# Will this change to a Trainium2 kernel pass its check?

The kernel runs 3 model parts in a row (eva02, sana, gemma270) on the 8 cores of one Trainium2 chip. It is written with Tile and Bass and kept as a source tree under src/, which a build step joins into one file. The check builds it, runs it in the instruction-level simulator with the race detector on, and compares the outputs with a reference. The source before the change passes.

## The change

~~~diff
--- a/src/common/exchange.py
+++ b/src/common/exchange.py
@@ -58,6 +58,23 @@
         self.sent[name] = (here, ENGINES, None)
         m.named.append(whole)
         return there
+    def probe(self, name, *after):
+        m, g = self.m, self.m.nc.gpsimd
+        scratch = m.nc.dram_tensor(f"probes_{name}", [1024, 2], FP32)[:, :]
+        if not hasattr(self, "pl"):
+            self.pl = m.tc.alloc_semaphore("probe_here")
+            self.pn = 0
+        sems = [m.tc.alloc_semaphore(f"probe_{name}_{r}") for r in range(1, 8)]
+        m.pool.wait(*after)
+        for arm in g.switch_core_id(n=ARMS):
+            rank = arm.logical % CORES
+            if rank:
+                g.remote_dma(scratch[rank * 128 : (rank + 1) * 128, :], m.const["zero"][:, 0:2], sems[rank - 1], self.pl, *route_to_first(arm.logical))
+            else:
+                g.sem_inc(self.pl, ENGINES)
+        self.pn += ENGINES
+        self.sent["probe"] = (self.pl, self.pn, None)
+        m.named.append(scratch)
     def await_at_first(self, there, whole):
         m, s = self.m, self.m.nc.sync
         total = (CORES - 1) * ENGINES
--- a/src/eva02/ffn.py
+++ b/src/eva02/ffn.py
@@ -50,6 +50,7 @@
         if c == C.HID_CHUNKS - 1:
             share_moments(m, L, g, last)
     m.stream.hold("s_v1", L.peer_half_at[1])
+    m.exchange.probe("gateup", last)
 def share_moments(m, L, g, last):
     mine, theirs = C.OWN_RECORDS[g], C.OWN_RECORDS[1 - g]
     L.half_at = getattr(L, "half_at", []) + [last]
--- a/src/eva02/project.py
+++ b/src/eva02/project.py
@@ -33,4 +33,5 @@
     L.z_read = m.pe.so_far
     peer = m.exchange.to_peer("zT", L.zT[1], L.zT[0], [own[3], own[7]])
     L.zT_at = [own, [peer] * C.KT]
+    m.exchange.probe("znorm", own[7])
 
--- a/src/gemma270/layer.py
+++ b/src/gemma270/layer.py
@@ -7,7 +7,9 @@
     qkv.rotate(m, L)
     next(tail)
     last_y1()
+    m.exchange.probe("q", L.q_at)
     attend.all_scores(m, L, lambda: qkv.factors(m, L))
+    m.exchange.probe("scores", L.s_at)
     m.preload("Exp")
 def from_scores(m, L):
     qkv.project_v(m, L)
@@ -17,6 +19,7 @@
     attend.values(m, L)
 def rest(m, L):
     project.project(m, L)
+    m.exchange.probe("xm", L.mix_at)
     ffn.norm(m, L)
     m.preload("Gelu_apprx_tanh")
     ffn.gate_up(m, L)
--- a/src/sana/layer.py
+++ b/src/sana/layer.py
@@ -3,13 +3,16 @@
 def to_state(m, L, cols, rows, y0_at, beside_norm, beside_state):
     qkv.begin(m, rows, ("k", 2), ("v", 0))
     back = beside_norm()
+    m.exchange.probe("y0", *[at for _, at in y0_at])
     norm_in.turned(m, L, cols, y0_at)
     back()
     m.dve.mark(m.nc.vector.memset(L.part, 0.0))
     qkv.keys(m, L, rows)
     qkv.values(m, L, rows)
     qkv.state(m, L)
-    mix.total(m, L, mix.trade(m, L))
+    got = mix.trade(m, L)
+    m.exchange.probe("state", L.part_at)
+    mix.total(m, L, got)
     qkv.queries(m, L, cols)
     beside_state()
 def from_state(m, L, cols, rows, beside_norm):
@@ -19,11 +22,13 @@
     project.project(m, L)
     back = beside_norm()
     project.turned(m, L, cols)
+    m.exchange.probe("h2", L.h2T_at[8])
     m.stream.hold("s_down3", L.peer_at)
     m.preload("Gelu_apprx_tanh")
     back()
     ffn.up(m, L, cols)
     m.preload("Sqrt")
+    m.exchange.probe("up", L.hidT_at[1][C.HID_KT - 1])
     L.sums = sums = pair.Sums(m, "s_part", L.part_peer, L.sent)
     rounded = []
     for c, (lane, (a, b)) in enumerate(zip((m.act, m.dve, m.act), C.SPANS)):
~~~

## Review

The diff adds a method probe to src/common/exchange.py that sends to a DRAM scratch, increments a new semaphore and writes self.sent["probe"]. This read asks what the existing methods of that file do with self.sent, with semaphores and with the remote sends beside the new method.

~~~text
$ cat -n src/common/exchange.py | sed -n '1,80p'
1	from concourse.replica_groups import get_cc_xor_peer_info, get_hbm_peer
2	from src.common.arena import FP32, WIDTH
3	ARMS, CORES = 128, 8
4	ENGINES = 8
5	def route_to_first(logical):
6	    peer = get_cc_xor_peer_info(logical, logical % CORES)
7	    mask, kept = peer.peer_dma_mask, 0
8	    for bit in range(16):
9	        if mask >> bit & 1 and kept.bit_count() < ENGINES:
10	            kept |= 1 << bit
11	    assert kept.bit_count() == ENGINES
12	    return peer.peer_pid, peer.peer_routing_id, kept
13	class Exchange:
14	    PAIR_ENGINES = 16
15	    def __init__(self, m):
16	        self.m = m
17	        self.at = 0
18	        self.sent = {}
19	    def box(self, name, shape, dtype):
20	        n = WIDTH[dtype]
21	        for d in shape[1:]:
22	            n *= d
23	        t = self.m.sbuf.place(name, shape, dtype, "mail", self.at)
24	        self.at += -(-n // 32) * 32
25	        return t
26	    def semaphores(self, name):
27	        return self.m.tc.alloc_semaphore(f"{name}_there"), self.m.tc.alloc_semaphore(f"{name}_here")
28	    def spread(self, name, out, in_, after, **pattern):
29	        m = self.m
30	        there, here = self.semaphores(name)
31	        m.pool.wait(*after)
32	        m.nc.gpsimd.remote_dma_broadcast_einops(out, in_, remote_sem=there, local_sem=here, **pattern)
33	        self.sent[name] = (here, m.nc.gpsimd.remote_dma_broadcast_local_sem_inc, None)
34	        return (there, 16, None)
35	    def hello(self, after):
36	        out = self.box("hello", [128, 8, 2], FP32)
37	        return self.spread("hello", out, self.m.const["zero"][:, 0:2], [after], repeat="R p c -> S p R c")
38	    def to_peer(self, name, out, in_, after):
39	        m, g = self.m, self.m.nc.gpsimd
40	        there, here = self.semaphores(name)
41	        m.pool.wait(*after)
42	        for arm in g.switch_core_id(n=ARMS):
43	            peer = get_hbm_peer(arm.pa)
44	            assert peer.peer_dma_mask.bit_count() == self.PAIR_ENGINES
45	            g.remote_dma(out, in_, there, here, peer.peer_pid, peer.peer_routing_id, peer.peer_dma_mask)
46	        self.sent[name] = (here, self.PAIR_ENGINES, None)
47	        return (there, self.PAIR_ENGINES, None)
48	    def to_first(self, name, whole, in_, after):
49	        m, g = self.m, self.m.nc.gpsimd
50	        there, here = self.semaphores(name)
51	        m.pool.wait(*after)
52	        for arm in g.switch_core_id(n=ARMS):
53	            rank = arm.logical % CORES
54	            if rank:
55	                g.remote_dma(whole[rank * 128 : (rank + 1) * 128, :], in_, there, here, *route_to_first(arm.logical))
56	            else:
57	                g.sem_inc(here, ENGINES)
58	        self.sent[name] = (here, ENGINES, None)
59	        m.named.append(whole)
60	        return there
61	    def await_at_first(self, there, whole):
62	        m, s = self.m, self.m.nc.sync
63	        total = (CORES - 1) * ENGINES
64	        s.wait_ge(there, (m.pid == 0) * total)
65	        s.clobber_nop([s.lower_ap(whole)])
66	        m.also[m.sp.mark(s.nop())] = [whole]
67	    def pass_after(self, mark, whole):
68	        m, s = self.m, self.m.nc.sync
69	        m.sp.wait(mark)
70	        s.keepalive_nop([s.lower_ap(whole)])
71	        m.also[m.sp.mark(s.nop())] = [whole]
72	    def settle(self, *arrivals):
73	        self.m.pool.wait(*self.sent.values(), *arrivals)
~~~

Lines 48 to 66 show to_first with one there semaphore, which await_at_first awaits; probe takes seven remote semaphores per name, and they have no waiter here. Hazards opened: semaphores running out, arrivals at core 0 that nothing awaits, partial local counts, DRAM scratch lifetime, and Pool queue order. Who reads m.named, sent and settle, and where else are semaphores allocated?

~~~text
$ grep -rnE 'named|settle|\.sent\b|alloc_semaphore|dram_tensor|to_first|await_at_first|pass_after|free_semaphore|\.spread\(|to_peer\(|semaphores\(|\.also' src
src/sana/mix.py:6:    return m.exchange.spread("shares", L.shares, L.part, [L.part_at], rearrange="R p (S c) -> S p R c")
src/sana/mix.py:11:    L.state_at = m.exchange.spread("state", L.state, L.total, [m.dve.mark(inst)], repeat="R p c -> S p (R c)")
src/sana/layer.py:27:    L.sums = sums = pair.Sums(m, "s_part", L.part_peer, L.sent)
src/sana/project.py:28:    L.peer_at = m.exchange.to_peer("s_hT", L.hT_peer, L.hT, [L.h2T_at[5], L.h2T_at[8]])
src/sana/plan.py:28:        self.sent = w3.put("sent", [128, C.D], BF16)
src/schedule.py:25:    y0_all = nc.dram_tensor("y0_all", [1024, 1024], outs[0].dtype)[:, :]
src/schedule.py:26:    y1_all = nc.dram_tensor("y1_all", [1024, 1152], outs[0].dtype)[:, :]
src/schedule.py:75:            there.append(m.exchange.to_first("y0", y0_all, E.y, [at for _, at in E.y_at]))
src/schedule.py:86:        wait.await_at_first(there[0], y0_all)
src/schedule.py:90:        gemma.to_scores(m, G, tail, S.y_at, lambda: there.append(wait.to_first("y1", y1_all, S.y, S.y_at)))
src/schedule.py:92:        wait.await_at_first(there[1], y1_all)
src/schedule.py:98:        wait.settle()
src/schedule.py:100:        wait.pass_after(G.all_at, y1_all)
src/common/stream.py:16:        self.sems = [m.tc.alloc_semaphore(f"slot{i}") for i in range(arena.SLOTS)]
src/common/machine.py:7:        self.sem = tc.alloc_semaphore(f"{name}_count")
src/common/machine.py:31:        self.sem = tc.alloc_semaphore(name)
src/common/machine.py:62:            self.also, self.named = {}, []
src/common/machine.py:65:            mine = [*self.sbuf.touched(body), self.psum.t[:], *self.named]
src/common/machine.py:69:            for (sem, value, _), tensors in self.also.items():
src/common/exchange.py:5:def route_to_first(logical):
src/common/exchange.py:18:        self.sent = {}
src/common/exchange.py:26:    def semaphores(self, name):
src/common/exchange.py:27:        return self.m.tc.alloc_semaphore(f"{name}_there"), self.m.tc.alloc_semaphore(f"{name}_here")
src/common/exchange.py:30:        there, here = self.semaphores(name)
src/common/exchange.py:33:        self.sent[name] = (here, m.nc.gpsimd.remote_dma_broadcast_local_sem_inc, None)
src/common/exchange.py:37:        return self.spread("hello", out, self.m.const["zero"][:, 0:2], [after], repeat="R p c -> S p R c")
src/common/exchange.py:38:    def to_peer(self, name, out, in_, after):
src/common/exchange.py:40:        there, here = self.semaphores(name)
src/common/exchange.py:46:        self.sent[name] = (here, self.PAIR_ENGINES, None)
src/common/exchange.py:48:    def to_first(self, name, whole, in_, after):
src/common/exchange.py:50:        there, here = self.semaphores(name)
src/common/exchange.py:55:                g.remote_dma(whole[rank * 128 : (rank + 1) * 128, :], in_, there, here, *route_to_first(arm.logical))
src/common/exchange.py:58:        self.sent[name] = (here, ENGINES, None)
src/common/exchange.py:59:        m.named.append(whole)
src/common/exchange.py:61:    def await_at_first(self, there, whole):
src/common/exchange.py:66:        m.also[m.sp.mark(s.nop())] = [whole]
src/common/exchange.py:67:    def pass_after(self, mark, whole):
src/common/exchange.py:71:        m.also[m.sp.mark(s.nop())] = [whole]
src/common/exchange.py:72:    def settle(self, *arrivals):
src/common/exchange.py:73:        self.m.pool.wait(*self.sent.values(), *arrivals)
(48 lines in all)
~~~

The grep shows schedule.py lines 86, 92, 98 and 100 calling the waits and settle, and machine.py line 62 creating named and also and lines 65 and 69 using them; the semaphore users are in stream.py, machine.py and exchange.py. This read asks where settle stands relative to the probes.

~~~text
$ cat -n src/schedule.py | sed -n '1,80p'
1	from concourse import mybir
2	from src.common import consts, order
3	from src.common.arena import Shelf
4	from src.common.exchange import Exchange
5	from src.common.machine import Machine
6	from src.common.stream import Stream
7	from src.eva02 import attend, layer as eva02, project, tokens
8	from src.eva02.plan import Plan as EvaPlan, loads as eva_loads
9	from src.gemma270 import cache, layer as gemma, tables as gemma_tables
10	from src.gemma270.plan import Plan as GemmaPlan, cols as gemma_cols, load_cache, loads as gemma_loads
11	from src.sana import layer as sana, norm_in, qkv as sana_qkv
12	from src.sana.plan import Plan as SanaPlan, loads as sana_loads
13	EVA_COLS = [("eva02_g_m", 8), ("eva02_b_m", 8), ("eva02_g_hid", 11), ("eva02_b_hid", 11), ("eva02_b_q", 1), ("eva02_b_k", 1), ("eva02_b_v", 1)]
14	SANA_COLS = [("sana_g_a", 9), ("sana_b_a", 9), ("sana_g_m", 9), ("sana_b_m", 9), ("sana_b_q", 9), ("sana_b_mup", 12)]
15	ROWS = [("eva02_b_gate", 0, 0), ("sana_b_o", 0, 1344), ("eva02_b_up", 32, 0), ("sana_b_mdown", 32, 1344)]
16	ROWS += [("sana_b_k", 64, 0), ("sana_b_v", 64, 1152), ("eva02_b_o", 96, 0), ("eva02_b_down", 96, 1024)]
17	def store(nc, pid, out, sent, own, a=0, b=128):
18	    if a == 0:
19	        nc.sync.dma_start(out=order.blocks(out[:, :])[0], in_=own)
20	    target = out[:, :].rearrange("(p s) d -> p s d", s=8)
21	    source = sent.rearrange("(s p) d -> p s d", s=8)
22	    nc.sync.dma_start(out=target[a:b, 1:8], in_=source[a:b, 1:8], cond=pid == 0)
23	def program(tc, ins, outs):
24	    nc = tc.nc
25	    y0_all = nc.dram_tensor("y0_all", [1024, 1024], outs[0].dtype)[:, :]
26	    y1_all = nc.dram_tensor("y1_all", [1024, 1152], outs[0].dtype)[:, :]
27	    m = Machine(tc, ins)
28	    m.stream, m.exchange = Stream(m), Exchange(m)
29	    m.stream.plan(eva_loads(ins) + sana_loads(ins) + gemma_loads(ins))
30	    E = EvaPlan(m)
31	    S = SanaPlan(m, E.y)
32	    G = GemmaPlan(m, S.y)
33	    shelf = Shelf(m.sbuf, "c", "const")
34	    consts.place(m, shelf)
35	    cols = consts.Columns(m, shelf, "e", EVA_COLS)
36	    scols = consts.Columns(m, shelf, "s", SANA_COLS)
37	    gcols = consts.Columns(m, shelf, "g", gemma_cols())
38	    rows = consts.Rows(m, shelf, 2496)
39	    strided = consts.Strided(m, shelf, "eva02_g_a", "eva02_b_a")
40	    def turn_keys(groups, banks, *lanes):
41	        back = [cache.turn_keys(m, G, n, bank) for n, bank in zip(groups, banks)]
42	        return lambda: [write(lane) for write, lane in zip(back, lanes)]
43	    with m.section("eva02_sana"):
44	        consts.load(m, m.act)
45	        tokens.load_all(m, E, lambda: strided.load(m.sp))
46	        consts.build(m)
47	        for x in (cols, scols, gcols):
48	            x.clear()
49	        cols.load(m.sp)
50	        eva02.begin(m, E)
51	        eva02.fill(m, E)
52	        rows.clear()
53	        eva02.projections(m, E, cols, strided)
54	        hello = m.exchange.hello(E.arm_at["k", 1])
55	        attend.run(m, E)
56	        m.preload("Sqrt")
57	        small = [lambda: rows.load(m.sp, ROWS), lambda: scols.load(m.sp), lambda: gcols.load(m.sp), lambda: tokens.load_own(m, E)]
58	        for load, upto in zip(small, ("e_gate0", "e_up0", "e_gate1", "e_up1")):
59	            m.stream.issue(upto=upto)
60	            load()
61	        m.stream.issue(upto="e_up2")
62	        load_cache(m, G, "k", E.early_free)
63	        load_cache(m, G, "v", [], [0])
64	        m.sp.wait(hello)
65	        project.trade(m, E, rows, lambda: turn_keys((0, 1), (3, 6), m.dve, m.act)())
66	        scols.turn(4)
67	        gcols.turn(5)
68	        m.sp.wait(E.recv_at)
69	        m.stream.issue(upto="e_down3")
70	        take = lambda i, view, out, mark: norm_in.take(m, S, i, view, out, mark)
71	        at_end = lambda: sana_qkv.begin(m, rows, ("k", 0), ("k", 1))
72	        eva02.rest(m, E, cols, rows, take, lambda: turn_keys([2], [7], m.act), at_end)
73	        load_cache(m, G, "v", [E.own_free], [1])
74	        def beside_norm():
75	            there.append(m.exchange.to_first("y0", y0_all, E.y, [at for _, at in E.y_at]))
76	            return turn_keys((3, 8), (7, 6), m.act, m.act)
77	        there = []
78	        sana.to_state(m, S, scols, rows, E.y_at, beside_norm, lambda: gemma_tables.build(m, G, gcols))
79	        sana.from_state(m, S, scols, rows, lambda: turn_keys((4, 5, 6, 7), (7, 1, 2, 3), m.dve, m.dve, m.dve, m.dve))
80	        m.stream.issue()
~~~

This read asks what the body's end orders, what value format the wait tuples have, and how the counters of the lanes work.

~~~text
$ cat -n src/common/machine.py | sed -n '1,80p'
1	from contextlib import contextmanager
2	from concourse import mybir
3	from src.common import arena
4	class Lane:
5	    def __init__(self, tc, engine, name):
6	        self.e = engine
7	        self.sem = tc.alloc_semaphore(f"{name}_count")
8	        self.n, self.seen, self.section = 0, {}, None
9	    def enter(self, section):
10	        self.n, self.section = 0, section
11	        self.seen = {k: v for k, v in self.seen.items() if k[1] is None}
12	    def mark(self, inst):
13	        inst.then_inc(self.sem, 1)
14	        self.n += 1
15	        return (self.sem, self.n, self.section)
16	    @property
17	    def so_far(self):
18	        return (self.sem, self.n, self.section)
19	    def wait(self, *marks):
20	        for m in marks:
21	            if isinstance(m, list):
22	                self.wait(*m)
23	            elif m is not None and m[2] in (None, self.section):
24	                sem, value, section = m
25	                key = (id(sem), section)
26	                if self.seen.get(key, 0) < value:
27	                    self.e.wait_ge(sem, value)
28	                    self.seen[key] = value
29	class Batch:
30	    def __init__(self, tc, name):
31	        self.sem = tc.alloc_semaphore(name)
32	        self.n = 0
33	    def add(self, lane, out, in_):
34	        lane.e.dma_start(out=out, in_=in_).then_inc(self.sem, 16)
35	        self.n += 16
36	    @property
37	    def all(self):
38	        return (self.sem, self.n, None)
39	class Machine:
40	    def __init__(self, tc, ins):
41	        nc = tc.nc
42	        self.tc, self.nc, self.ins = tc, nc, ins
43	        self.pe = Lane(tc, nc.tensor, "pe")
44	        self.act = Lane(tc, nc.scalar, "act")
45	        self.dve = Lane(tc, nc.vector, "dve")
46	        self.pool = Lane(tc, nc.gpsimd, "pool")
47	        self.sp = Lane(tc, nc.sync, "sp")
48	        self.lanes = (self.pe, self.act, self.dve, self.pool, self.sp)
49	        self.sbuf = arena.Sbuf(nc)
50	        self.psum = arena.Psum(nc)
51	        self.const = {}
52	        self.stream = None
53	        self.exchange = None
54	    @contextmanager
55	    def section(self, name):
56	        done = {}
57	        for lane in self.lanes:
58	            lane.enter(name)
59	        self.psum.free = [None] * 8
60	        before = {i.name for i in self.nc.all_instructions()}
61	        with self.tc.tile_critical(name=name, done=done):
62	            self.also, self.named = {}, []
63	            yield self
64	            body = [i for i in self.nc.all_instructions() if i.name not in before]
65	            mine = [*self.sbuf.touched(body), self.psum.t[:], *self.named]
66	            for lane in self.lanes[:4]:
67	                if lane.n:
68	                    done[(lane.sem, lane.n)] = mine
69	            for (sem, value, _), tensors in self.also.items():
70	                done[(sem, value)] = tensors
71	    def preload(self, function):
72	        self.nc.scalar.preload_act_table(getattr(mybir.ActivationFunctionType, function))
73	    def bank_wait(self, bank):
74	        self.pe.wait(self.psum.free[bank])
75	    def bank_free(self, mark, *banks):
76	        for b in banks:
77	            self.psum.free[b] = mark
~~~

Lines 56 to 70 of machine.py show that done lists the counts of the first four lanes and the also marks, and lines 19 to 28 show that Lane.wait skips marks of another section. In schedule.py line 43 opens the first section; line 80 is the last shown. This read asks what follows, where settle stands relative to the gemma probes, and what the program's end waits for.

~~~text
$ cat -n src/schedule.py | sed -n '80,110p'
80	        m.stream.issue()
81	    with tc.manual_schedule(engines={mybir.EngineType.SP}):
82	        last_layer(m, E, S, G, outs, there, y0_all, y1_all, rows)
83	def last_layer(m, E, S, G, outs, there, y0_all, y1_all, rows):
84	    nc, wait = m.nc, m.exchange
85	    with m.section("y0_there"):
86	        wait.await_at_first(there[0], y0_all)
87	    store(nc, m.pid, outs[0], y0_all, E.y)
88	    with m.section("gemma270_scores"):
89	        tail = sana.finish(m, S, rows)
90	        gemma.to_scores(m, G, tail, S.y_at, lambda: there.append(wait.to_first("y1", y1_all, S.y, S.y_at)))
91	    with m.section("y1_there"):
92	        wait.await_at_first(there[1], y1_all)
93	    store(nc, m.pid, outs[1], y1_all, S.y, 0, 80)
94	    with m.section("gemma270_values"):
95	        gemma.from_scores(m, G)
96	    with m.section("gemma270_rest"):
97	        gemma.rest(m, G)
98	        wait.settle()
99	    with m.section("tokens_there"):
100	        wait.pass_after(G.all_at, y1_all)
101	    store(nc, m.pid, outs[1], y1_all, S.y, 80, 128)
102	    nc.sync.dma_start(out=outs[2].rearrange("n (k d) -> (n k) d", d=128), in_=G.rows[0 : 16 * 5, :])
~~~

Lane.wait at machine.py lines 19 to 28 shows no upper bound on semaphores; the probes add seven for each of nine names plus one. This grep asks in lib where alloc_semaphore and the semaphore limit are defined, and what is done with them at release.

~~~text
$ grep -rnE 'def alloc_semaphore|NUM_SEMAPHORES|num_semaphores|[Oo]ut of semaphores|def remote_dma\b|def sem_clear|free_semaphores|def switch_core_id' lib/concourse
(library or docs, not printed)
~~~

Lines 96 to 98 of schedule.py put settle in the last compute section, after gemma.rest and so after its probe, and lines 86 and 92 await y0 and y1 at worker 1; no line awaits the seven probe semaphores. The lib grep pointed to tile_rust.pyi line 734 for alloc_semaphore. What does it say about the count, the clearing at close and remote increments?

~~~text
$ cat -n lib/concourse/tile_rust.pyi | sed -n '715,775p'
(library or docs, not printed)
~~~

The same lib grep gives no number of semaphores. This grep asks in docs what is said of semaphore supply, of the end of a kernel, and of remote increments that arrive after a clear.

~~~text
$ grep -rnE '256 semaphores|semaphores (are|per)|out of semaphores|remote_sem|local_sem|exit barrier|end of the kernel|kernel end|never waited|in flight at|outstanding' docs
(library or docs, not printed)
~~~

The docs lines state 256 semaphores per core. By tile_rust.pyi line 734 on, a semaphore taken with alloc_semaphore is cleared and freed at the close of the context, unless a critical section has done so before with free_semaphores, so an unawaited arrival may meet that clear; whether the supply suffices stays open. 02-tile.md line 171 adds a hazard for which Tile has no rule: a REBASE, which resets the rings of remote-DMA descriptors, that comes while an earlier DMA of GpSimd is unfinished. What do the libraries say of remote sends, rings, and clears against remote increments?

~~~text
$ grep -rnE 'REBASE|remote increment|stray increment|other cores?'"'"' (increment|send|arrival)|poison set|local_sem.{0,60}(wait|clear|arriv)|semaphore.{0,60}(at close|close\(|kernel'"'"'s end|end of the kernel)' lib/concourse
(library or docs, not printed)
~~~

The grep points to open_sends.py lines 1 and 2, on ring resets beside open sends; bass_core_rust.pyi line 558 speaks of a budget per reset region. A comment in the library kernel ring_reducescatter.py, line 679 on, is about remote increments still on their way as a loop around the kernel resets semaphores. What is the ring budget, and do nine further sends, 128 rows of 8 bytes each, reach it?

~~~text
$ cat -n lib/concourse/bass_core_rust.pyi | sed -n '535,590p'
(library or docs, not printed)
~~~

Lines 535 to 567 name a budget per REBASE region, in a comment on remote_dma_broadcast_einops, but print no value, so the ring hazard stays open. The probe semaphores have no waiter, while bass_interp.py line 5487 speaks of remote increments. Does the simulator or its stub say what happens to a clear or a finish with an unawaited remote increment, and are the limits printed anywhere?

~~~text
$ grep -rnE 'DESCS_PER_BLOCK.{0,80}[0-9]|(clear|cleared|clears).{0,60}(remote|unordered|other core|never waited)|(remote|increment|update)[a-z ]{0,40}(unordered|not ordered|never waited|after the clear|races)|[Rr]ace.{0,50}(sem_clear|clear)|SEMAPHORES *=|(exit|end|final)[- ](barrier|clear).{0,40}(core|remote)|leftover|non-?zero.{0,30}semaphore|semaphore.{0,30}non-?zero' lib/concourse
(library or docs, not printed)
~~~

That grep did not answer: its pattern matched 17708 lines, and those printed concern vector opcodes. The earlier grep pointed to bass_interp.py line 5487, where remote increments matter. For the seven probe semaphores that worker 1 never awaits in the diff, what does the simulator examine around that line?

~~~text
$ cat -n lib/concourse/bass_interp.py | sed -n '5465,5530p'
(library or docs, not printed)
~~~

Yes: in bass_interp.py, lines 5479 to 5492 hold a check at the end of the program. With a race detector and check_outstanding_dma set, and once a deadlock is ruled out, it refuses, among other things, increments by a DMA or another core that no engine of the receiving core waited for. The probe arrivals at core 0 are such increments. Still open: semaphore supply, ring budget per reset, and marks passed to probe. Which outcome does the check give?

## Verdict

1. The change adds nine probes. In each, ranks 1 to 7 send zero columns to DRAM scratch at the first core and increment one of seven remote semaphores there, and the shared local semaphore pl at home.
2. Before, to_first (exchange.py 48 to 60) sent y0 and y1 on a there semaphore, and await_at_first (61 to 66), called at schedule.py 86 and 92, awaited 7 x 8 increments at the first core.
3. Now pl is covered: pn is cumulative, self.sent["probe"] keeps the last total, its section field is None, and settle (72 to 73, called at schedule.py 98) follows the last probe. Overwriting the entry loses nothing.
4. The remote side has no waiter in the diff: probe keeps the seven semaphores in a local list and returns nothing. m.named (machine.py 65 to 68) lists scratch under lane counts only, and no also entry covers its arrivals. A sender's wait on pl is not a wait at the receiver.
5. The weightiest risk therefore likely fires: the end-of-program check at bass_interp.py 5479 to 5492, with a race detector and check_outstanding_dma set, refuses DMA or remote increments that no engine of the receiving core waited for; by tile_rust.pyi 734 to 737 these semaphores are cleared and freed at the close of the context, unless a critical section has done so before with free_semaphores.
6. Open and weighed lower: 9 x 7 + 1 = 64 more semaphores against the 256 on the core, of which some are reserved and whose existing use was not counted; the ring budget per REBASE region; the marks passed to probe, not opened. A refusal through supply or rings stays possible.

Forecast: semaphore race.

## The check

~~~text
tile_stack_eva02_sana_gemma270.py: 43 modules, 2055 lines
E   concourse.bass_interp.WorkerRaceCondition: Worker process crashed during simulation: 1 (exit code 1)
E   Worker 1 raised bass_rust.SemaphoreRace: Pool (I-8723) clears semaphore 150:probe_znorm_1 from 8 to 0 but is not ordered after these increments of it, which may then land after it:
E     core 1 (I-1849) (incremented it to 8)
1 failed
~~~

## Finding the cause

The check names probe_znorm_1: Pool clears it from 8 to 0, and core 1's increment is unordered with that clear. The waits of await_at_first use m.pid on nc.sync. On which engine is pid held, and which lines use it?

~~~text
$ grep -rnE '\bpid\b|wait_ge|clobber_nop|keepalive_nop' src
src/schedule.py:17:def store(nc, pid, out, sent, own, a=0, b=128):
src/schedule.py:22:    nc.sync.dma_start(out=target[a:b, 1:8], in_=source[a:b, 1:8], cond=pid == 0)
src/schedule.py:87:    store(nc, m.pid, outs[0], y0_all, E.y)
src/schedule.py:93:    store(nc, m.pid, outs[1], y1_all, S.y, 0, 80)
src/schedule.py:101:    store(nc, m.pid, outs[1], y1_all, S.y, 80, 128)
src/common/machine.py:27:                    self.e.wait_ge(sem, value)
src/common/exchange.py:81:        s.wait_ge(there, (m.pid == 0) * total)
src/common/exchange.py:82:        s.clobber_nop([s.lower_ap(whole)])
src/common/exchange.py:87:        s.keepalive_nop([s.lower_ap(whole)])
src/gemma270/plan.py:45:        src = m.ins[f"gemma270_{n}_past"][bass.ds(m.pid + 8 * b, 1), 0, :, :].squeeze(0)
src/eva02/tokens.py:27:    m.pid = m.nc.sync.partition_id()
src/eva02/tokens.py:29:    b.add(m.sp, L.own, order.blocks(m.ins["eva02_x"][:, :])[bass.ds(m.pid, 1)].squeeze(0))
~~~

Does check.log name further semaphores or source lines for worker 1?

~~~text
$ grep -rnE 'Race|probe_|clears|not ordered|increment|src/|schedule|Error' check.log
2:INFO:   [tile-sched] seeded slot tags at schedule_block entry: 0
30:bass_rust.SemaphoreRace: Pool (I-8723) clears semaphore 150:probe_znorm_1 from 8 to 0 but is not ordered after these increments of it, which may then land after it:
45:E   concourse.bass_interp.WorkerRaceCondition: Worker process crashed during simulation: 1 (exit code 1)
46:E   Worker 1 raised bass_rust.SemaphoreRace: Pool (I-8723) clears semaphore 150:probe_znorm_1 from 8 to 0 but is not ordered after these increments of it, which may then land after it:
47:E     core 1 (I-1849) (incremented it to 8)
50:INFO     concourse:_compat.py:1108   [tile-sched] seeded slot tags at schedule_block entry: 0
~~~

A cure would wait on nc.sync, as await_at_first does, with a value that depends on the core. What do the library stubs say of wait_ge with a register value and of clobber_nop?

~~~text
$ grep -rnE 'def wait_ge|def clobber_nop|def keepalive_nop' lib/concourse
(library or docs, not printed)
~~~

The grep in src shows m.pid taken by nc.sync at tokens.py line 27 and used in the wait at exchange.py line 81; the stub grep printed signatures without semantics, so those stay unread. check.log lines 30 and 46 name one semaphore. Do waits on nc.sync, in the section tokens_there, order the remote increments before Pool's clears?

SemaphoreRace: Pool (I-8723) clears semaphore 150, probe_znorm_1, from 8 to 0, and core 1's increment (I-1849) is not ordered before the clear. The increment is the remote half of the g.remote_dma in probe, the method the change adds to exchange.py; sems[rank - 1] for rank 1 receives 8 at core 0. The sender's wait in settle covers the local semaphore pl and orders nothing at core 0. The new method neither returns nor stores sems, so no engine of core 0 can wait for them. In to_first, by contrast, there is returned and await_at_first (now exchange.py line 81) waits for it on nc.sync. The patch records all probe semaphores and lets nc.sync wait for 8 on each at pid 0, and for 0 elsewhere, in pass_after, which schedule.py line 100 calls after all probes.

~~~diff
--- a/src/common/exchange.py
+++ b/src/common/exchange.py
@@ -16,6 +16,7 @@
         self.m = m
         self.at = 0
         self.sent = {}
+        self.probes = []
     def box(self, name, shape, dtype):
         n = WIDTH[dtype]
         for d in shape[1:]:
@@ -65,6 +66,7 @@
             self.pl = m.tc.alloc_semaphore("probe_here")
             self.pn = 0
         sems = [m.tc.alloc_semaphore(f"probe_{name}_{r}") for r in range(1, 8)]
+        self.probes += sems
         m.pool.wait(*after)
         for arm in g.switch_core_id(n=ARMS):
             rank = arm.logical % CORES
@@ -84,6 +86,9 @@
     def pass_after(self, mark, whole):
         m, s = self.m, self.m.nc.sync
         m.sp.wait(mark)
+        due = (m.pid == 0) * ENGINES
+        for sem in self.probes:
+            s.wait_ge(sem, due)
         s.keepalive_nop([s.lower_ap(whole)])
         m.also[m.sp.mark(s.nop())] = [whole]
     def settle(self, *arrivals):
~~~

The kernel likely passes: each probe semaphore is awaited at core 0 before the clear, and the sync engine's order likely reaches Pool's clears as it does for y0 and y1. The remaining risk is a further unordered increment on another semaphore, or a refusal of the register value shared by the waits.

~~~text
tile_stack_eva02_sana_gemma270.py: 43 modules, 2060 lines
Relative error of output 0 in the simulator: 4.547e-03
Relative error of output 1 in the simulator: 4.136e-03
Relative error of output 2 in the simulator: 5.522e-03
1 passed
~~~

The fix was run again with one part left out at a time (lines of the changed kernel):
- src/common/exchange.py:19: needed; without it: E   AttributeError: 'common_exchange__Exchange' object has no attribute 'probes'. Did you mean: 'probe'?
- src/common/exchange.py:68: needed; without it: E   concourse.bass_interp.WorkerRaceCondition: Worker process crashed during simulation: 1 (exit code 1)
- src/common/exchange.py:87: needed; without it: E   concourse.bass_interp.WorkerRaceCondition: Worker process crashed during simulation: 1 (exit code 1)

## Why

The method probe in src/common/exchange.py gives each of ranks 1 to 7 its own remote semaphore at the first core but keeps the seven handles in a local list, and no engine there waits on them. settle makes Pool wait for the local semaphore pl, which covers a core's own sends and not arrivals from others. The check raised SemaphoreRace: Pool clears probe_znorm_1 from 8 to 0, unordered after core 1's increment. With the handles recorded and awaited on nc.sync in pass_after, the check passed; with src/common/exchange.py:68 or src/common/exchange.py:87 left out, a WorkerRaceCondition came back, its semaphore not printed. The runs did not test the probe semaphores singly.

In these runs, the check failed where remote semaphores of sends to the first core had no wait there, and passed where nc.sync awaited them, as await_at_first does for y0 and y1.

Read before the verdict: src/common/exchange.py:1-80, src/schedule.py:1-80, src/common/machine.py:1-80, src/schedule.py:80-110, lib/concourse/tile_rust.pyi:715-775, lib/concourse/bass_core_rust.pyi:535-590, lib/concourse/bass_interp.py:5465-5530.
